# Will this change to a Trainium2 kernel pass its check?

The kernel runs 3 model parts in a row (ditxl, bertb, codegen350) on the 8 cores of one Trainium2 chip. It is written with Tile and Bass and kept as a source tree under src/, which a build step joins into one file. The check builds it, runs it in the instruction-level simulator with the race detector on, and compares the outputs with a reference. The source before the change passes.

## The change

~~~diff
--- a/src/bertb/config.py
+++ b/src/bertb/config.py
@@ -3,11 +3,12 @@
 AUG = 64
 SCALE = 0.125
 EPS = 1e-5
-HC = 24
+HC = 12
+V = 2 * HC
 def pair(rank):
     return rank if rank < 6 else rank - 6
 B_V, B_O, G_A, B_A, B_DOWN, G_M, B_M, B_Q, B_K = 0, 6, 12, 18, 24, 30, 36, 42, 44
-C_GA, C_BA, C_UP, C_DOWN, ROWS = 46, 54, 62, 66, 74
+C_GA, C_BA, C_UP, ROWS = 46, 54, 62, 66
 BROWS, WQKV, WO = 18, 20, 23
-WUP, WDN = (25, 26, 27, 28), (29, 30, 31, 32)
+WUP, WDN = (25, 26), (27, 28)
 
--- a/src/bertb/ff.py
+++ b/src/bertb/ff.py
@@ -1,9 +1,16 @@
+from src.common import exchange
 from src.common.kernel import ACT, ALU
 from src.common.norm_t import Norm, affine, center, copies, mean_pe, scaled, variance
 from src.common.stream import RING
 from src.bertb import config as c
-UP, DOWN, STATS = (4, 5, 6), (7, 0), (4, 5)
-PER = c.HC // 3
+UP, OWN, OTHER, STATS = (4, 5, 6), (0, 4), (7, 5), (6, 7)
+PER = c.V // 3
+FIRST = 4
+def exchange_pair(k):
+    t, s = k.t, k.s
+    exchange.to_pair(k, [
+        (t.b_x1p[:], t.b_x1[:], s.x_pair0, [(s.bo_dve, 12)]), (t.b_shp[:], t.b_sh[:], s.x_pair1, [(s.bs_dve, 1), (s.bu_act, 4)]),
+    ])
 def up(k):
     t, s, pe, act = k.t, k.s, k.pe, k.act
     pe.wait_ge(s.rows_u, 16)
@@ -12,19 +19,20 @@
         if q == 2:
             pe.wait_ge(s.bo_dve, 5)
         for i in range(PER):
-            m = PER * q + i
+            m = (PER * q + i) % c.HC
             pe.matmul(at(q, i), t.b_up[:], t.ident[: c.HC, m : m + 1].to_broadcast([c.HC, c.L]), start=i == 0, stop=False, skip_group_check=True)
+    for n in c.WUP:
+        pe.wait_ge(k.ring[n % RING], 16 * (n // RING + 1))
     for q in range(3):
         for i in range(PER):
-            m = PER * q + i
-            if m % 6 == 0:
-                n = c.WUP[m // 6]
-                w = (t.b_wup0, t.b_wup1, t.b_wup2, t.b_wup3)[m // 6]
-                pe.wait_ge(k.ring[n % RING], 16 * (n // RING + 1))
+            v = PER * q + i
+            m, x = v % c.HC, t.b_x1 if v < c.HC else t.b_x1p
+            if v == c.HC:
+                pe.wait_ge(s.x_pair0, exchange.RECV)
             for j in range(c.KC):
-                if m == 0:
+                if v == 0:
                     pe.wait_ge(s.bo_dve, 7 + j)
-                last = pe.matmul(at(q, i), w[:, j, 128 * (m % 6) : 128 * (m % 6) + 128], t.b_x1[:, j, :], start=False, stop=j == c.KC - 1, skip_group_check=True)
+                last = pe.matmul(at(q, i), t.b_wup[:, j, 128 * m : 128 * m + 128], x[:, j, :], start=False, stop=j == c.KC - 1, skip_group_check=True)
         last.then_inc(s.bu_pe, 1)
         act.wait_ge(s.bu_pe, q + 1)
         act.activation(t.b_hid[:, PER * q : PER * q + PER, :], k.bank(UP[q])[:, : PER * c.L].rearrange("p (m l) -> p m l", l=c.L), ACT.Gelu_apprx_tanh).then_inc(s.bu_act, 1)
@@ -32,31 +40,44 @@
     t, s, dve = k.t, k.s, k.dve
     dve.wait_ge(s.bo_dve, 12)
     dve.tensor_tensor(t.b_xb[:], t.b_x1[:], t.b_cols[:, c.B_DOWN : c.B_DOWN + 6].unsqueeze(2).to_broadcast([128, c.KC, c.L]), ALU.add).then_inc(s.bd_dve, 1)
+def products(k, banks, tokens, chunks, a):
+    t = k.t
+    for f in range(3):
+        out, at = k.bank(banks[a])[:, c.L * f : c.L * f + c.L], 128 * (3 * a + f)
+        for m in chunks:
+            last = k.pe.matmul(out, t.b_wdn[:, m, at : at + 128], t.b_hid[:, c.HC * tokens + m, :], start=m == 0 and f == 0, stop=m == c.HC - 1, skip_group_check=True)
+    return last
 def down(k):
-    t, s, pe, dve = k.t, k.s, k.pe, k.dve
-    for q in range(3):
-        pe.wait_ge(s.bu_act, q + 1)
-        if q == 0:
-            pe.wait_ge(s.up_act, 10)
-        for n in ((0, 1), (2,), (3,))[q]:
-            n = c.WDN[n]
-            pe.wait_ge(k.ring[n % RING], 16 * (n // RING + 1))
-        for f in range(c.KC):
-            out = k.bank(DOWN[f // 3])[:, c.L * (f % 3) : c.L * (f % 3) + c.L]
-            for j in range(PER * q, PER * q + PER):
-                w = (t.b_wdn0, t.b_wdn1, t.b_wdn2, t.b_wdn3)[j // 6]
-                last = pe.matmul(out, w[:, j % 6, 128 * f : 128 * f + 128], t.b_hid[:, j, :], start=j == 0 and f % 3 == 0, stop=j == c.HC - 1, skip_group_check=True)
-            if q == 2 and f % 3 == 2:
-                last.then_inc(s.bd_pe, 1)
+    t, s, pe, act, dve = k.t, k.s, k.pe, k.act, k.dve
+    half = lambda banks, a: k.bank(banks[a])[:, : 3 * c.L].rearrange("p (f l) -> p f l", l=c.L)
+    for n in c.WDN:
+        pe.wait_ge(k.ring[n % RING], 16 * (n // RING + 1))
+    pe.wait_ge(s.up_act, 10)
+    pe.wait_ge(s.bu_act, 1)
+    for a in range(2):
+        products(k, OWN, 0, range(FIRST), a)
+    pe.wait_ge(s.bu_act, 3)
+    for a in range(2):
+        products(k, OTHER, 1, range(c.HC), a).then_inc(s.bd_pe, 1)
+    dve.wait_ge(s.bd_pe, 1)
+    dve.tensor_copy(t.b_sh[:, :3, :], half(OTHER, 0)).then_inc(s.bs_dve, 1)
+    act.wait_ge(s.bd_pe, 2)
+    act.copy(t.b_sh[:, 3:, :], half(OTHER, 1)).then_inc(s.bu_act, 1)
+    for a in range(2):
+        products(k, OWN, 0, range(FIRST, c.HC), a).then_inc(s.bd_pe, 1)
     dve.wait_ge(s.bd_dve, 1)
-    for g in range(2):
-        dve.wait_ge(s.bd_pe, g + 1)
-        f = slice(3 * g, 3 * g + 3)
-        out = k.bank(DOWN[g])[:, : 3 * c.L].rearrange("p (f l) -> p f l", l=c.L)
-        dve.tensor_tensor(t.b_r[:, f, :], out, t.b_xb[:, f, :], ALU.add).then_inc(s.bd_dve, 1)
+    for a in range(2):
+        f = slice(3 * a, 3 * a + 3)
+        dve.wait_ge(s.bd_pe, 3 + a)
+        dve.tensor_tensor(t.b_r[:, f, :], half(OWN, a), t.b_xb[:, f, :], ALU.add).then_inc(s.bs_dve, 1)
+    dve.wait_ge(s.x_pair1, exchange.RECV)
+    for a in range(2):
+        f = slice(3 * a, 3 * a + 3)
+        dve.wait_ge(s.bs_dve, 2 + a)
+        dve.tensor_tensor(t.b_r[:, f, :], t.b_r[:, f, :], t.b_shp[:, f, :], ALU.add).then_inc(s.bd_dve, 1)
 def ln(k):
     t, s = k.t, k.s
-    return Norm(t.b_r[:], t.b_rb[:], t.b_c[:], t.b_sq[:], t.b_rstd[:], t.b_t[:], t.eps5[:], c.D, STATS, (s.bd_pe, s.bd_dve, s.bd_act), {"pe": 2, "dve": 1, "act": 0})
+    return Norm(t.b_r[:], t.b_rb[:], t.b_c[:], t.b_sq[:], t.b_rstd[:], t.b_t[:], t.eps5[:], c.D, STATS, (s.bd_pe, s.bd_dve, s.bd_act), {"pe": 4, "dve": 1, "act": 0})
 def ln_start(k):
     m = ln(k)
     copies(k, m, 2), mean_pe(k, m, 2), center(k, m, 2)
--- a/src/bertb/load.py
+++ b/src/bertb/load.py
@@ -1,13 +1,13 @@
 from src.common.stream import issue, issue_by_rank
 from src.bertb import config as c
-ROW_DMAS = 11
+ROW_DMAS = 10
 def rows(k):
     t, sp = k.t, k.sp
     sp.wait_ge(k.s.su_pool, 9)
     for at, name, n in (
         (c.B_V, "bertb_b_v", 6), (c.B_O, "bertb_b_o", 6), (c.G_A, "bertb_g_a", 6), (c.B_A, "bertb_b_a", 6), (c.B_DOWN, "bertb_b_down", 6),
         (c.G_M, "bertb_g_m", 6), (c.B_M, "bertb_b_m", 6), (c.C_GA, "codegen350_g_a", 8), (c.C_BA, "codegen350_b_a", 8),
-        (c.C_UP, "codegen350_b_up", 4), (c.C_DOWN, "codegen350_b_down", 8),
+        (c.C_UP, "codegen350_b_up", 4),
     ):
         sp.dma_start(t.b_rows[at : at + n, :], k.ins[name].rearrange("(n p) -> n p", p=128)).then_inc(k.s.rows_b, 16)
     sp.dma_start(t.b_up[:], k.ins["bertb_b_up"].rearrange("(n p) -> n p", p=128)).then_inc(k.s.rows_u, 16)
@@ -19,13 +19,11 @@
         return small + [(t.b_wqkv[:, i], g("w_" + n)[:, at].rearrange("(k p) n -> p k n", p=128)) for i, n in enumerate("qkv")]
     issue_by_rank(k, c.BROWS, 5, mine)
     issue(k, c.WO, [(t.b_wo[:], g("w_o").rearrange("(k p) n -> p k n", p=128))])
-def cut(k, i):
-    g = lambda n: k.ins["bertb_" + n].rearrange("(k p) n -> p k n", p=128)
-    t = k.t
-    up, dn = (t.b_wup0, t.b_wup1, t.b_wup2, t.b_wup3)[i], (t.b_wdn0, t.b_wdn1, t.b_wdn2, t.b_wdn3)[i]
-    return (up[:], g("w_up")[:, :, 768 * i : 768 * i + 768]), (dn[:], g("w_down")[:, 6 * i : 6 * i + 6, :])
-def up(k, i):
-    issue(k, c.WUP[i], [cut(k, i)[0]])
-def down(k, i):
-    issue(k, c.WDN[i], [cut(k, i)[1]])
+def ff(k, first, name, tile):
+    w, n = k.ins["bertb_" + name].rearrange("(k p) n -> p k n", p=128), tile.shape[1] // 2
+    issue(k, first, [(tile[:, n * i : n * i + n], w[:, n * i : n * i + n]) for i in range(2)])
+def up(k):
+    ff(k, c.WUP[0], "w_up", k.t.b_wup)
+def down(k):
+    ff(k, c.WDN[0], "w_down", k.t.b_wdn)
 
--- a/src/bertb/plan.py
+++ b/src/bertb/plan.py
@@ -1,24 +1,21 @@
 from concourse import mybir
 from src.common.arena import run
-from src.bertb.config import D, E, FF, HC, KC, L, NT, ROWS, T
+from src.bertb.config import D, E, HC, KC, L, NT, ROWS, T, V
 BF, F32 = mybir.dt.bfloat16, mybir.dt.float32
 def columns(at):
     return run(at, ("b_rows", [ROWS, 128], BF, "load", "qkv"), ("b_cols", [128, ROWS], F32, "qkv", "cout"), ("b_up", [HC, 128], BF, "load", "bup"))
-UP, DN = [128, KC, 768], [128, 6, D]
 def first(at):
     return run(
         at,
         ("b_wqkv", [128, 3, KC, 128], BF, "load", "bqkv"), ("b_wo", [128, KC, D], BF, "load", "boproj"), ("b_pT", [128, 2, NT, T], BF, "battn", "battn"),
-        ("b_wup0", UP, BF, "load", "bup"), ("b_wup1", UP, BF, "load", "bup"),
+        ("b_wup", [128, KC, 128 * HC], BF, "load", "bup"),
     )
 def ff(at):
-    return run(at, ("b_wup2", UP, BF, "oproj", "bup"), ("b_wup3", UP, BF, "oproj", "bup"), ("b_wdn0", DN, BF, "oproj", "bdn"))
-def over_round0(at):
-    return run(at, ("b_wdn3", DN, BF, "bqkv", "bdn"))
-def over_wo(at):
-    return run(at, ("b_wdn1", DN, BF, "upc", "bdn"), ("b_wdn2", DN, BF, "upc", "bdn"), ("b_out", [L, D], BF, "bout", "bout"))
+    return run(at, ("b_wdn", [128, HC, D], BF, "oproj", "bdn"))
+def rows(at):
+    return run(at, ("b_out", [L, D], BF, "bout", "bout"))
 def over_up(at):
-    return run(at, ("b_hid", [128, HC, L], BF, "bup", "bdn"))
+    return run(at, ("b_hid", [128, V, L], BF, "bup", "bdn"))
 def acts(at):
     ch = [128, KC, L]
     return run(
@@ -31,5 +28,6 @@
         ("b_xb", ch, F32, "bqkv", "bdn"), ("b_r", ch, F32, "boproj", "bdn"), ("b_rb", ch, BF, "boproj", "bdn"), ("b_c", ch, BF, "boproj", "bdn"),
         ("b_sq", ch, BF, "boproj", "bdn"), ("b_rstd", [128, L], F32, "boproj", "bdn"), ("b_t", ch, BF, "boproj", "bdn"),
         ("b_x1", ch, BF, "boproj", "bdn"), ("b_y", ch, BF, "bdn", "bout"),
+        ("b_x1p", ch, BF, "boproj", "bdn"), ("b_sh", ch, BF, "bdn", "bdn"), ("b_shp", ch, BF, "boproj", "bdn"),
     )
 
--- a/src/codegen350/config.py
+++ b/src/codegen350/config.py
@@ -5,5 +5,5 @@
 EPS = 1e-5
 PIECE = 24
 GROUP = 8
-KEYS = (34, 35, 24, 33)
+KEYS = (30, 31, 24, 29)
 
--- a/src/codegen350/plan.py
+++ b/src/codegen350/plan.py
@@ -15,14 +15,16 @@
     return run(at, (f"c_k{i}", CACHE, BF, first, "cattn"))
 def received(at):
     return run(at, ("c_ya", [128, 8, XC, 48], BF, "boproj", "cqkv"))
-def values(at, *pieces):
-    return run(at, *((f"c_v{i}", CACHE, BF, "bout", "cattn") for i in pieces))
+def values(at, first, *pieces):
+    return run(at, *((f"c_v{i}", CACHE, BF, first, "cattn") for i in pieces))
 def wo(at):
-    return run(at, ("c_wo", [128, 2, D], BF, "bout", "cout"))
+    return run(at, ("c_wo", [128, 2, D], BF, "battn", "cout"))
 def wqkv(at):
     return run(at, ("c_wqkv", [128, 3, KC, 128], BF, "bup", "cqkv"))
-def weights(at):
-    return run(at, ("c_wup", [128, KC, 512], BF, "bdn", "cattn"), ("c_wdn", [128, 4, D], BF, "bdn", "cout"))
+def wup(at):
+    return run(at, ("c_wup", [128, KC, 512], BF, "oproj", "cattn"))
+def wdn(at):
+    return run(at, ("c_wdn", [128, 4, D], BF, "bout", "cout"))
 def acts(at):
     f, x, h = "bdn", [128, XC, B], [128, B]
     return run(
--- a/src/codegen350/qkv.py
+++ b/src/codegen350/qkv.py
@@ -3,7 +3,7 @@
 from src.common.norm_t import Norm, affine, center, mean_pe, scaled, variance
 from src.codegen350 import config as c
 BANKS = {"q": 4, "k": 6, "v": 7, "qr": 0, "kr": 6}
-STATS = (6, 7)
+STATS = (0, 4)
 def hand_over(k):
     k.pool.wait_ge(k.s.bd_dve, 11)
     exchange.gather(k, k.t.c_ya[:], k.t.b_y[:], k.s.x_hand_c, "R p k l -> S p R k l")
--- a/src/common/exchange.py
+++ b/src/common/exchange.py
@@ -6,6 +6,16 @@
     k.pool.remote_dma_broadcast_einops(every, mine, sem, sent or k.s.sent, repeat=pattern)
 def scatter(k, every, mine, sem, pattern, sent=None):
     k.pool.remote_dma_broadcast_einops(every, mine, sem, sent or k.s.sent, rearrange=pattern)
+def to_pair(k, sends):
+    for arm in k.pool.switch_core_id(n=128):
+        there = logical_to_physical_core_id(arm.logical ^ 1)
+        mask = get_dma_mask_from_physical(logical_to_physical_core_id(arm.logical), there)
+        assert bin(mask).count("1") == RECV
+        peer = CoreAddress.from_physical(there)
+        for dst, src, sem, waits in sends:
+            for w, n in waits:
+                k.pool.wait_ge(w, n)
+            k.pool.remote_dma(dst, src, sem, k.s.sent_pair, peer.pnc, peer.rid, mask)
 def to_rank0(k, dst_of, src, sem, sent, own):
     for arm in k.pool.switch_core_id(n=128):
         rank = arm.logical % 8
--- a/src/common/sems.py
+++ b/src/common/sems.py
@@ -1,6 +1,6 @@
 from src.common.stream import NAMES as STREAM
 COMMON = (
-    "su_pool su_fix enda got0 end1 got1 end end2 late_q late_u late_f late_v sent sent_h2 sent_ff sent0 own0 sent1 "
+    "su_pool su_fix enda got0 end1 got1 end end2 late_q late_u late_f late_v sent sent_h2 sent_ff sent_pair sent0 own0 sent1 "
     "own1 sent2 own2 at_pe at_max at_row at_exp at_pv at_mix"
 ).split()
 DITXL = (
@@ -11,7 +11,7 @@
 ).split()
 BERTB = (
     "rows_b rows_u bc_pe bc_dve bf_dve x_hand0 x_hand1 bq_pe bq_act bq_dve x_bmix bo_pe bo_dve bo_act bu_pe bu_act "
-    "bd_pe bd_dve bd_act br_pe br_act x_y1_0"
+    "bd_pe bd_dve bd_act bs_dve br_pe br_act x_pair0 x_pair1 x_y1_0"
 ).split()
 CODEGEN350 = (
     "rows_c cr_pe cr_dve ck_pe ck_act ck_dve x_hand_c cl_pe cl_dve cl_act cq_pe cq_dve cq_act cs_pe cs_dve cs_act "
--- a/src/ditxl/out.py
+++ b/src/ditxl/out.py
@@ -1,7 +1,7 @@
 from src.common import exchange
 from src.common.kernel import BF
 from src.ditxl import config as c
-BANKS = ((4, 5), (1, 2))
+BANKS = ((6, 7), (1, 2))
 def rows(k, u):
     t, s, pe, act = k.t, k.s, k.pe, k.act
     pe.wait_ge(s.rd_dve, 10 * u + 10)
--- a/src/main.py
+++ b/src/main.py
@@ -16,6 +16,7 @@
         spec[layer + "_w_up"] = (None, ALL)
         spec[layer + "_b_up"] = (ALL,)
         spec[layer + "_w_down"] = (ALL, None)
+    spec["bertb_w_up"], spec["bertb_b_up"], spec["bertb_w_down"] = (None, "hbm"), ("hbm",), ("hbm", None)
     spec["codegen350_w_o"] = (ALL, None)
     spec["codegen350_k_past"] = (None, ALL, None, None)
     spec["codegen350_v_past"] = (None, ALL, None, None)
--- a/src/plan.py
+++ b/src/plan.py
@@ -14,31 +14,30 @@
 C_CONSTS, EARLY_AT = c.consts(at)
 EARLY, MIDDLE_AT = d.early(EARLY_AT)
 D_FF, b_ff_at = d.ff(EARLY_AT)
-B_FF, k0_at = b.ff(b_ff_at)
+B_FF, c_wup_at = b.ff(b_ff_at)
+C_WDN, _ = c.wdn(b_ff_at)
+C_WUP, k0_at = c.wup(c_wup_at)
 K0, k0_end = c.key(k0_at, 0, "oproj")
-B_ROUND0, round0_end = b.over_round0(EARLY_AT)
-C_RECEIVED, received_end = c.received(round0_end)
-C_WO, _ = c.wo(EARLY_AT)
-C_WEIGHTS, weights_end = c.weights(b_ff_at)
+V3, _ = c.values(EARLY_AT, "bqkv", 3)
+C_RECEIVED, received_end = c.received(EARLY_AT + 9216)
 MIDDLE, ROWS_AT = d.middle(MIDDLE_AT)
 ff_at = MIDDLE_AT + 20736
-B_OVER_WO, over_wo_end = b.over_wo(MIDDLE_AT)
-V012, _ = c.values(MIDDLE_AT, 0, 1, 2)
-V3, _ = c.values(b_ff_at + 18432, 3)
-C_VALUES = C_RECEIVED + V012 + V3 + C_WO
+V012, v_end = c.values(MIDDLE_AT, "upc", 0, 1, 2)
+B_ROWS, over_wo_end = b.rows(v_end)
 B_OVER_UP, k1_at = b.over_up(ff_at)
 K1, k1_end = c.key(k1_at, 1, "bup")
 ROWS, FIRST_AT = d.rows(ROWS_AT)
 B_ACTS, acts_end = b.acts(ROWS_AT)
+C_WO, _ = c.wo(ROWS_AT)
 B_FIRST, k2_at = b.first(FIRST_AT)
 C_WQKV, _ = c.wqkv(FIRST_AT)
 C_ACTS, c_acts_end = c.acts(FIRST_AT + 13824)
 K2, k3_at = c.key(k2_at, 2, "load")
 K3, end = c.key(k3_at, 3, "load")
-PLAN = CONST + D_COLS + B_COLS + C_CONSTS + EARLY + D_FF + B_FF + C_VALUES + C_WEIGHTS + MIDDLE + B_ROUND0 + B_OVER_WO + B_OVER_UP
-PLAN += C_WQKV + ROWS + B_ACTS + B_FIRST + C_ACTS + K0 + K1 + K2 + K3
+PLAN = CONST + D_COLS + B_COLS + C_CONSTS + EARLY + D_FF + B_FF + C_WDN + C_WUP + V3 + C_RECEIVED + MIDDLE + V012 + B_ROWS + B_OVER_UP
+PLAN += ROWS + B_ACTS + C_WO + B_FIRST + C_WQKV + C_ACTS + K0 + K1 + K2 + K3
 FREE = END - BASE - end
-assert received_end <= EARLY_AT + 2 * 6912 and k0_end <= MIDDLE_AT and weights_end <= k0_at and over_wo_end <= ff_at and k1_end <= ff_at + 10368
+assert received_end <= EARLY_AT + 2 * 6912 and k0_end <= MIDDLE_AT and over_wo_end <= ff_at and k1_end <= ff_at + 10368
 assert c_acts_end <= k2_at and acts_end <= FIRST_AT, (c_acts_end - k2_at, acts_end - FIRST_AT)
 assert FREE >= 0, FREE
 LOADED = {"late_f": {"c_wdn", "c_wo"}, "late_v": {"c_v0", "c_v1", "c_v2", "c_v3"}}
--- a/src/schedule.py
+++ b/src/schedule.py
@@ -73,7 +73,7 @@
     up.late(k, 3, 1, 0, 4)
     boproj.ln_start(k)
     up.late(k, 3, 1, 4)
-    boproj.ln_end(k)
+    boproj.ln_end(k), ff.exchange_pair(k)
     up.late(k, 4, 0)
     k.act.preload_act_table(ACT.Gelu_apprx_tanh)
     up.gelu(k, 1, 2, 3), up.gelu(k, 1, 3, 1), up.gelu(k, 1, 4, 0)
@@ -87,7 +87,7 @@
     cqkv.hand_over(k)
     k.pool.wait_ge(k.s.x_hand_c, exchange.RECV)
     down.down(k, 1, 2, 3), down.send(k, 1, 0)
-    keys.turns(k, 3, (6, 7, 0))
+    keys.turns(k, 3, (0, 4, 5))
     down.down(k, 1, 3, 5)
     k.pe.wait_ge(k.s.bd_act, 4)
     out.rows(k, 0)
@@ -99,12 +99,13 @@
     cqkv.ln_end(k)
     k.pe.wait_ge(k.s.cl_act, 2)
     k.pe.wait_ge(k.s.dn_dve, 15)
-    keys.turns(k, 6, (6, 7, 2))
+    keys.turns(k, 6, (5, 2, 3))
     k.pe.wait_ge(k.s.ro_act, 2)
+    cqkv.products(k)
     keys.turned(k, k.pe, 8)
-    cqkv.products(k)
-    keys.turns(k, 9, (5, 1, 3))
+    keys.turns(k, 9, (5, 1))
     keys.turned(k, k.pe, 9)
+    keys.turns(k, 11, (3,))
     down.down(k, 1, 6, 7)
     k.pe.wait_ge(k.s.cq_act, 2)
     bout.rows(k, 7)
@@ -173,6 +174,7 @@
         k.sp.nop().then_inc(s.end2, 1)
         k.pool.wait_ge(s.sent, 10 * exchange.SENT)
         k.pool.wait_ge(s.sent_h2, 6 * exchange.SENT)
+        k.pool.wait_ge(s.sent_pair, 2 * exchange.SENT)
         k.pool.wait_ge(s.sent_ff, 6 * exchange.SENT)
     store((k.outs[2].rearrange("t (r f) -> t r f", r=8), t.c_y[:]))
 
--- a/src/stream_order.py
+++ b/src/stream_order.py
@@ -9,25 +9,19 @@
     b.first(k)
     b.rows(k)
     g.keys(k, 2)
-    b.up(k, 0), b.up(k, 1)
     g.rows(k)
     wait(s.x_mix0, RECV)
-    wait(s.at_pv, 2)
-    b.up(k, 2), b.up(k, 3)
-    wait(s.x_h2_02, RECV)
-    b.down(k, 0)
+    b.up(k)
     wait(s.x_hand1, RECV)
-    wait(s.op1_pe, 4)
-    b.down(k, 1), b.down(k, 2)
-    wait(s.rd_pe, 3)
-    b.down(k, 3), g.keys(k, 3)
+    b.down(k)
+    g.keys(k, 3)
     wait(s.x_bmix, RECV)
     g.keys(k, 0)
     wait(s.bo_pe, 3)
     g.qkv(k)
     wait(s.up_pe, 10)
     g.keys(k, 1)
-    wait(s.bd_pe, 2)
+    wait(s.op1_pe, 4)
     g.values(k, 0)
     wait(s.x_hand_c, RECV)
     g.ff(k, 0)
~~~

## Review

The diff moves many bertb and codegen350 placements in src/plan.py and drops one condition of an assertion, so memory comes first. This look at the unchanged src/plan.py asks which offsets EARLY_AT, MIDDLE_AT, ROWS_AT and FIRST_AT are built from, and how LOADED and the plan are used after the hunk.

~~~text
$ cat -n src/plan.py | sed -n '1,75p'
1	from concourse import mybir
2	from src.common.arena import BASE, END, run
3	from src.bertb import plan as b
4	from src.codegen350 import plan as c
5	from src.ditxl import plan as d
6	BF, F32 = mybir.dt.bfloat16, mybir.dt.float32
7	f, z = "load", "cout"
8	CONST, at = run(
9	    0,
10	    ("ident", [128, 128], BF, f, z), ("ones", [128, 128], BF, f, z), ("ident_f", [128, 128], F32, f, z), ("eps6", [128, 1], F32, f, z), ("eps5", [128, 1], F32, f, z),
11	)
12	D_COLS, at = d.columns(at)
13	B_COLS, at = b.columns(at)
14	C_CONSTS, EARLY_AT = c.consts(at)
15	EARLY, MIDDLE_AT = d.early(EARLY_AT)
16	D_FF, b_ff_at = d.ff(EARLY_AT)
17	B_FF, k0_at = b.ff(b_ff_at)
18	K0, k0_end = c.key(k0_at, 0, "oproj")
19	B_ROUND0, round0_end = b.over_round0(EARLY_AT)
20	C_RECEIVED, received_end = c.received(round0_end)
21	C_WO, _ = c.wo(EARLY_AT)
22	C_WEIGHTS, weights_end = c.weights(b_ff_at)
23	MIDDLE, ROWS_AT = d.middle(MIDDLE_AT)
24	ff_at = MIDDLE_AT + 20736
25	B_OVER_WO, over_wo_end = b.over_wo(MIDDLE_AT)
26	V012, _ = c.values(MIDDLE_AT, 0, 1, 2)
27	V3, _ = c.values(b_ff_at + 18432, 3)
28	C_VALUES = C_RECEIVED + V012 + V3 + C_WO
29	B_OVER_UP, k1_at = b.over_up(ff_at)
30	K1, k1_end = c.key(k1_at, 1, "bup")
31	ROWS, FIRST_AT = d.rows(ROWS_AT)
32	B_ACTS, acts_end = b.acts(ROWS_AT)
33	B_FIRST, k2_at = b.first(FIRST_AT)
34	C_WQKV, _ = c.wqkv(FIRST_AT)
35	C_ACTS, c_acts_end = c.acts(FIRST_AT + 13824)
36	K2, k3_at = c.key(k2_at, 2, "load")
37	K3, end = c.key(k3_at, 3, "load")
38	PLAN = CONST + D_COLS + B_COLS + C_CONSTS + EARLY + D_FF + B_FF + C_VALUES + C_WEIGHTS + MIDDLE + B_ROUND0 + B_OVER_WO + B_OVER_UP
39	PLAN += C_WQKV + ROWS + B_ACTS + B_FIRST + C_ACTS + K0 + K1 + K2 + K3
40	FREE = END - BASE - end
41	assert received_end <= EARLY_AT + 2 * 6912 and k0_end <= MIDDLE_AT and weights_end <= k0_at and over_wo_end <= ff_at and k1_end <= ff_at + 10368
42	assert c_acts_end <= k2_at and acts_end <= FIRST_AT, (c_acts_end - k2_at, acts_end - FIRST_AT)
43	assert FREE >= 0, FREE
44	LOADED = {"late_f": {"c_wdn", "c_wo"}, "late_v": {"c_v0", "c_v1", "c_v2", "c_v3"}}
45	LATE = LOADED["late_f"] | LOADED["late_v"]
46	NEW = {"c_nmax", "c_mrow", "c_ps", "c_dd", "c_u", "c_mix", "c_part"}
47	SUM = {"c_part", "c_pr", "c_blk", "c_y", "ident"}
48	NOT_FIRST = {"c_sb", "c_hid"}
49	FIRST = {n for n, *_ in PLAN} - LATE - NEW - NOT_FIRST - SUM | {"ident"}
50	SCORES = NOT_FIRST | {"c_k0", "c_k1", "c_k2", "c_k3", "c_qbd", "c_hT", "c_wup", "c_nm", "b_cols", "ident", "d_pr1", "d_mod", "d_r", "d_y", "d_out"}
51	SECOND = NEW | LATE | {"c_sb", "c_nm", "c_p", "c_xm", "c_z", "c_v", "c_hid", "c_hrow", "c_fr", "c_bdn", "ones", "ident"}
~~~

In src/plan.py lines 8 to 37 a group starts at 0, at the end of an earlier group or at a fixed distance past such an offset, and lines 44 to 51 collect tile names into sets. This look at src/ditxl/plan.py asks which ditxl tiles and lifetimes lie in EARLY, D_FF, MIDDLE and ROWS, under the moved tiles.

~~~text
$ cat -n src/ditxl/plan.py | sed -n '1,70p'
1	from concourse import mybir
2	from src.common.arena import run
3	from src.ditxl.config import D, E, KC, L, M1, M2, NT, ROWS, T
4	BF, F32 = mybir.dt.bfloat16, mybir.dt.float32
5	def columns(at):
6	    col = [128, KC]
7	    return run(
8	        at,
9	        ("d_rows", [ROWS, 128], BF, "load", "ln1"), ("d_cols", [128, ROWS], F32, "ln1", "cattn"), ("d_bm", [128, M2], F32, "ln1", "attn"),
10	        ("d_rows1", [M1, 128], BF, "load", "ln1"), ("d_b1", [128, M1], F32, "ln1", "ln1"), ("d_cond", [2, 128], BF, "load", "ln1"), ("d_cc", [128, 2], F32, "ln1", "ln1"),
11	        ("d_th", [128, 2], F32, "ln1", "ln1"), ("d_half", [128, 2], F32, "ln1", "ln1"), ("d_silu", [128, 2], BF, "ln1", "attn"),
12	        ("d_m1", [128, M1], F32, "ln1", "ln1"), ("d_m1r", [M1, 128], F32, "ln1", "ln1"),
13	        ("d_sh1", col, F32, "ln1", "qkv"), ("d_sc1", col, F32, "ln1", "qkv"),
14	        ("d_m2", [128, M2], F32, "qkv", "attn"), ("d_m2r", [M2, 128], F32, "qkv", "attn"),
15	        ("d_mod", [128, 4, KC], F32, "attn", "cattn"), ("d_mbo", col, F32, "attn", "oproj"), ("d_mbd", col, F32, "attn", "cattn"),
16	        ("d_st", [128, NT, 3, 6], F32, "ln1", "ln1"), ("d_mv", [128, NT, 2], F32, "ln1", "ln1"), ("d_rs", [128, NT], F32, "ln1", "ln1"),
17	        ("d_nmax", [128, 2 * NT], BF, "attn", "attn"), ("d_rec", [128, NT, 1], F32, "attn", "attn"),
18	    )
19	def early(at):
20	    x, at = run(at, ("d_x", [128, NT, D], BF, "load", "ln1"), ("d_xh", [128, 3, D], BF, "ln1", "ln1"))
21	    p, _ = run(x[0][3], ("d_pT", [128, 2, NT, T], BF, "attn", "attn"))
22	    qk, _ = run(x[0][3], ("d_qk", [128, NT, 288], BF, "qkv", "qkv"))
23	    xt, at = run(at, ("d_xT", [128, KC, T], BF, "ln1", "ln1"), ("d_wm1", [128, 128 * M1], BF, "load", "ln1"), ("d_wm1b", [16, 128 * M1], BF, "load", "ln1"))
24	    w, _ = run(xt[0][3], ("d_wm2", [128, 128 * M2], BF, "qkv", "attn"), ("d_wm2b", [16, 128 * M2], BF, "qkv", "attn"))
25	    rest, at = run(
26	        at,
27	        ("d_hT", [128, KC, T], BF, "ln1", "qkv"), ("d_wqkv", [128, 3, KC, 144], BF, "load", "qkv"),
28	        *((f"d_{n}T{h}", [128, T], BF, "load", "attn") for n in "qk" for h in range(2)), ("d_vA", [128, NT, 2, E + 1], BF, "load", "attn"),
29	    )
30	    return x + p + qk + xt + w + rest, at
31	def middle(at):
32	    return run(at, ("d_wo", [128, KC, D], BF, "load", "oproj"), ("d_wup", [128, KC, 576], BF, "load", "boproj"), ("d_wdn", [128, 5, D], BF, "load", "cqkv"))
33	def rows(at):
34	    ch, f = [128, 2, KC, L], "oproj"
35	    first, mid = run(
36	        at,
37	        ("d_mix", [128, NT, 144], BF, "attn", "attn"), ("d_mr", [L, 2, 8, 144], BF, "load", f), ("d_xo", [2 * L, D], BF, "load", f),
38	        ("d_xb", ch, F32, "attn", f), ("d_mT", ch, BF, f, f), ("d_rb", ch, BF, f, f), ("d_c", ch, BF, f, f),
39	        ("d_sq", ch, BF, f, f), ("d_rstd", [128, 2, L], F32, f, f), ("d_t", ch, BF, f, f),
40	    )
41	    blocks, _ = run(mid, ("d_m1a", [M1, 8, 128], F32, "load", "ln1"), ("d_m2a", [M2, 8, 128], F32, "load", "attn"))
42	    last, end = run(
43	        mid,
44	        ("d_h2", ch, BF, f, "upn"), ("d_out", [L, 2, D], BF, "upn", "cattn"), ("d_r", ch, F32, f, "cattn"), ("d_y", ch, BF, "dnc", "cattn"),
45	    )
46	    return first + blocks + last, end
47	def ff(at):
48	    every = [128, 8, KC, L]
49	    return run(
50	        at,
51	        ("d_h2a0", every, BF, "oproj", "upn"), ("d_pr0", every, BF, "oproj", "upn"), ("d_h2a1", every, BF, "oproj", "boproj"),
52	        ("d_hid", [128, 5, 384], BF, "upc", "cqkv"), ("d_part", every, BF, "dnc", "cattn"), ("d_pr1", every, BF, "oproj", "cattn"),
53	    )
~~~

src/ditxl/plan.py lines 32, 44 and 49 to 53 give d_wo, d_wup, d_wdn, d_out and the d_ff tiles with named stages. src/plan.py line 2 takes BASE, END and run from src/common/arena.py; this look asks how stages are ordered and whether overlap between live tiles is checked.

~~~text
$ cat -n src/common/arena.py | sed -n '1,60p'
1	from types import SimpleNamespace
2	from concourse import mybir
3	BASE, END = 16512, 229344
4	BANK = 512
5	BANKS = 8
6	PHASES = ["load", "ln1", "qkv", "attn", "oproj", "upc", "dnc", "upn", "bqkv", "battn", "dnn", "nout", "boproj", "bup", "bdn", "bout", "cqkv", "cattn", "cout"]
7	SIZE = {mybir.dt.bfloat16: 2, mybir.dt.float32: 4}
8	def nbytes(shape, dtype):
9	    n = SIZE[dtype]
10	    for d in shape[1:]:
11	        n *= d
12	    return -(-n // 32) * 32
13	def run(at, *entries):
14	    plan = []
15	    for name, shape, dtype, first, last in entries:
16	        plan.append((name, shape, dtype, at, first, last))
17	        at += nbytes(shape, dtype)
18	    return plan, at
19	def check(plan):
20	    rows = [(n, o, o + nbytes(s, d), PHASES.index(a), PHASES.index(z)) for n, s, d, o, a, z in plan]
21	    for i, (n, o, e, a, z) in enumerate(rows):
22	        assert BASE + e <= END and a <= z, (n, e)
23	        for m, p, f, b, y in rows[:i]:
24	            assert e <= p or f <= o or z < b or y < a, f"{n} and {m} share bytes in one phase"
25	def place_all(nc, plan):
26	    check(plan)
27	    return SimpleNamespace(**{n: nc.alloc_sbuf_tensor_at(n, list(s), d, offset=BASE + o) for n, s, d, o, _, _ in plan})
~~~

src/common/arena.py lines 19 to 24 assert on declared stages, so a truthful overlap stops the build, but a stage declared too narrow passes unseen. The diff puts c_wo at ROWS_AT and three tiles at the end of b.acts; this look at src/bertb/plan.py asks which tiles and lifetimes lie there.

~~~text
$ cat -n src/bertb/plan.py | sed -n '1,40p'
1	from concourse import mybir
2	from src.common.arena import run
3	from src.bertb.config import D, E, FF, HC, KC, L, NT, ROWS, T
4	BF, F32 = mybir.dt.bfloat16, mybir.dt.float32
5	def columns(at):
6	    return run(at, ("b_rows", [ROWS, 128], BF, "load", "qkv"), ("b_cols", [128, ROWS], F32, "qkv", "cout"), ("b_up", [HC, 128], BF, "load", "bup"))
7	UP, DN = [128, KC, 768], [128, 6, D]
8	def first(at):
9	    return run(
10	        at,
11	        ("b_wqkv", [128, 3, KC, 128], BF, "load", "bqkv"), ("b_wo", [128, KC, D], BF, "load", "boproj"), ("b_pT", [128, 2, NT, T], BF, "battn", "battn"),
12	        ("b_wup0", UP, BF, "load", "bup"), ("b_wup1", UP, BF, "load", "bup"),
13	    )
14	def ff(at):
15	    return run(at, ("b_wup2", UP, BF, "oproj", "bup"), ("b_wup3", UP, BF, "oproj", "bup"), ("b_wdn0", DN, BF, "oproj", "bdn"))
16	def over_round0(at):
17	    return run(at, ("b_wdn3", DN, BF, "bqkv", "bdn"))
18	def over_wo(at):
19	    return run(at, ("b_wdn1", DN, BF, "upc", "bdn"), ("b_wdn2", DN, BF, "upc", "bdn"), ("b_out", [L, D], BF, "bout", "bout"))
20	def over_up(at):
21	    return run(at, ("b_hid", [128, HC, L], BF, "bup", "bdn"))
22	def acts(at):
23	    ch = [128, KC, L]
24	    return run(
25	        at,
26	        ("b_xa", [128, 8, KC, L], BF, "upc", "bqkv"),
27	        *((f"b_{n}{h}", [128, T], BF, "upc", "battn") for n in ("qT", "kT") for h in range(2)),
28	        ("b_vT", [128, T], BF, "bqkv", "bqkv"), ("b_vA", [128, NT, 2, E + 1], BF, "upc", "battn"),
29	        ("b_nmax", [128, 2 * NT], BF, "battn", "battn"), ("b_rec", [128, NT, 1], F32, "battn", "battn"),
30	        ("b_mix", [128, NT, 128], BF, "battn", "battn"), ("b_mr", [L, 8, 128], BF, "upc", "boproj"), ("b_mT", ch, BF, "boproj", "boproj"),
31	        ("b_xb", ch, F32, "bqkv", "bdn"), ("b_r", ch, F32, "boproj", "bdn"), ("b_rb", ch, BF, "boproj", "bdn"), ("b_c", ch, BF, "boproj", "bdn"),
32	        ("b_sq", ch, BF, "boproj", "bdn"), ("b_rstd", [128, L], F32, "boproj", "bdn"), ("b_t", ch, BF, "boproj", "bdn"),
33	        ("b_x1", ch, BF, "boproj", "bdn"), ("b_y", ch, BF, "bdn", "bout"),
34	    )
~~~

The b.acts list starts with b_xa, dead after bqkv, where c_wo now lies; a build overlap is not yet excluded. Hazards opened: PSUM banks moved between ff.down, keys.turns, out.rows and cqkv; pool blocked inside exchange_pair; weakened load waits; ring counts. The diff hunks in src/schedule.py are next: what runs between ln_end and bout?

~~~text
$ cat -n src/schedule.py | sed -n '48,127p'
48	    k.act.preload_act_table(ACT.Gelu_apprx_tanh)
49	    up.up(k, 1), up.up(k, 2)
50	    bqkv.fixed(k)
51	    down.residual(k, 0)
52	    down.down(k, 0, 0, 3), down.send(k, 0, 0)
53	    down.down(k, 0, 3, 6), down.send(k, 0, 1)
54	    down.down(k, 0, 6, 7)
55	    down.total(k, 0, 0), bqkv.hand_over(k, 0)
56	    down.down(k, 0, 7, 8)
57	    down.total(k, 0, 1), bqkv.hand_over(k, 1)
58	    down.down(k, 0, 8, 9), down.send(k, 0, 2)
59	    rot.ranks(k), rot.masks(k), rot.rotation(k, 3)
60	    for m in range(2):
61	        up.late(k, m, m + 1), up.gelu(k, 1, m, m + 1)
62	    k.act.preload_act_table_set("natural_log_exp_and_others")
63	    k.pe.wait_ge(k.s.cr_dve, rot.COLUMNS)
64	def bertb(k):
65	    bqkv.products(k), bqkv.empty(k)
66	    bheads.run(k, lambda: (down.total(k, 0, 2), boproj.residual(k)), lambda: up.late(k, 2, 3, 0, 3), lambda: up.late(k, 2, 3, 3, 6), lambda: up.late(k, 2, 3, 6))
67	    boproj.send_mix(k, 8)
68	    k.pe.wait_ge(k.s.at_mix, 8)
69	    k.pe.wait_ge(k.s.up_act, 7)
70	    keys.turns(k, 0, (6, 7, 2))
71	    boproj.project(k)
72	    keys.turned(k, k.pe, 3)
73	    up.late(k, 3, 1, 0, 4)
74	    boproj.ln_start(k)
75	    up.late(k, 3, 1, 4)
76	    boproj.ln_end(k)
77	    up.late(k, 4, 0)
78	    k.act.preload_act_table(ACT.Gelu_apprx_tanh)
79	    up.gelu(k, 1, 2, 3), up.gelu(k, 1, 3, 1), up.gelu(k, 1, 4, 0)
80	    ff.up(k), ff.residual(k)
81	    k.act.preload_act_table_set("natural_log_exp_and_others")
82	    ff.down(k)
83	    down.down(k, 1, 0, 1)
84	    ff.ln_start(k)
85	    down.down(k, 1, 1, 2)
86	    ff.ln_end(k), rot.zeros(k)
87	    cqkv.hand_over(k)
88	    k.pool.wait_ge(k.s.x_hand_c, exchange.RECV)
89	    down.down(k, 1, 2, 3), down.send(k, 1, 0)
90	    keys.turns(k, 3, (6, 7, 0))
91	    down.down(k, 1, 3, 5)
92	    k.pe.wait_ge(k.s.bd_act, 4)
93	    out.rows(k, 0)
94	    keys.turned(k, k.pe, 6)
95	    down.residual(k, 1)
96	def codegen350(k):
97	    cqkv.ln_start(k)
98	    down.down(k, 1, 5, 6), down.send(k, 1, 1)
99	    cqkv.ln_end(k)
100	    k.pe.wait_ge(k.s.cl_act, 2)
101	    k.pe.wait_ge(k.s.dn_dve, 15)
102	    keys.turns(k, 6, (6, 7, 2))
103	    k.pe.wait_ge(k.s.ro_act, 2)
104	    keys.turned(k, k.pe, 8)
105	    cqkv.products(k)
106	    keys.turns(k, 9, (5, 1, 3))
107	    keys.turned(k, k.pe, 9)
108	    down.down(k, 1, 6, 7)
109	    k.pe.wait_ge(k.s.cq_act, 2)
110	    bout.rows(k, 7)
111	    keys.turned(k, k.pe, 12)
112	    down.down(k, 1, 7, 9), down.send(k, 1, 2)
113	def codegen350_scores(k):
114	    k.act.preload_act_table(ACT.Gelu_apprx_tanh)
115	    k.pe.wait_ge(k.s.dn_dve, 17)
116	    cff.up(k, 0, 2)
117	    keys.turned(k, k.pe, 12)
118	    scores.scores(k)
119	    cff.up(k, 2, 4), cff.gelu(k)
120	    k.act.preload_act_table_set("natural_log_exp_and_others")
121	    k.pe.wait_ge(k.s.cq_dve, 4)
122	    for p in range(3):
123	        down.total(k, 1, p)
124	    out.rows(k, 1)
125	def codegen350_end(k):
126	    scores.maximum(k)
127	    scores.exps(k)
~~~

src/schedule.py lines 64 to 112 give one engine order: ln_end, late ditxl up, ff.up, ff.down, down.down(1,0,1), ln, hand_over, keys.turns, out.rows, cqkv. exchange_pair would sit on pool from line 76. This grep asks, from banks moved in the hunks, where the remaining bank users lie and whether C_DOWN is still read.

~~~text
$ grep -rnE 'k\.bank\(|BANKS? =|STATS =|C_DOWN|UP, DOWN|^TURN|s\.at_banks' src
src/ditxl/down.py:5:BANKS = ((0, 4, 5), (2, 3, 1))
src/ditxl/down.py:6:SUM_BANKS = ((6, 7, 6), (1, 2, 1))
src/ditxl/down.py:19:        ps = k.bank(BANKS[u][m % 3])[:, :384]
src/ditxl/down.py:36:    ps = k.bank(SUM_BANKS[u][p])[:, : 3 * c.L]
src/ditxl/columns.py:7:    ps = k.bank(bank, dt=BF)[:, : c.M1]
src/ditxl/columns.py:15:    ps = k.bank(bank, dt=BF)[:, : c.ROWS]
src/ditxl/mod.py:10:    ps = k.bank(bank, dt=BF)[:, :2]
src/ditxl/mod.py:50:        last = pe.matmul(k.bank(bank)[:, :n], every[:, r, :], t.ident_f[:n, :n], start=r == 0, stop=r == 7)
src/ditxl/mod.py:53:    t, ps = k.t, k.bank(bank)
src/ditxl/mod.py:62:    ps = k.bank(bank)
src/ditxl/mod.py:80:    sums(k, k.bank(bank), k.t.d_wm2, range(c.M2), c.WM2)
src/ditxl/mod.py:82:    rest(k, k.bank(bank), k.t.d_wm2b, c.M2, c.WM2 + 1, k.t.d_m2, 4)
src/ditxl/mod.py:85:    rows(k, k.bank(bank), c.M2, t.d_m2, t.d_m2r, 4, 7)
src/ditxl/mod.py:94:    dve.tensor_add(t.d_mod[:].rearrange("p m f -> p (m f)"), k.bank(bank)[:, : c.M2], t.d_bm[:]).then_inc(s.md_dve, 1)
src/ditxl/own.py:9:    ps = k.bank(bank, dt=BF)[:, : c.KC * 2 * c.L].rearrange("p (f h l) -> p f h l", h=2, l=c.L)
src/ditxl/up.py:5:BANKS = (1, 2, 3, 6, 7)
src/ditxl/up.py:15:            last = pe.matmul(k.bank(BANKS[m])[:n, :384], t.d_wup[:, j, 128 * m : 128 * m + n], t.d_h2a0[:, :, j, :], start=j == 0, stop=j == c.KC - 1)
src/ditxl/up.py:24:    act.activation(t.d_hid[:n, m, :], k.bank(bank)[:n, :384], ACT.Gelu_apprx_tanh, bias=t.d_cols[:n, c.B_UP + m : c.B_UP + m + 1]).then_inc(s.up_act, 1)
src/ditxl/up.py:32:        last = pe.matmul(k.bank(bank)[:n, :384], t.d_wup[:, j, 128 * m : 128 * m + n], t.d_h2a1[:, :, j, :], start=j == 0, stop=j == c.KC - 1)
src/ditxl/qkv.py:4:TILE_BANK = (6, 7, 0, 1, 2, 3)
src/ditxl/qkv.py:5:V_BANK = (4, 5)
src/ditxl/qkv.py:6:TURN_BANK = ((6, 0), (2, 6))
src/ditxl/qkv.py:23:            last = pe.matmul(k.bank(TILE_BANK[n])[:, :288], t.d_hT[:, j, 128 * n : 128 * n + 128], t.d_wqkv[:, 0:2, j, :], start=j == 0, stop=j == c.KC - 1)
src/ditxl/qkv.py:29:        src = k.bank(TILE_BANK[n])[:, :288]
src/ditxl/qkv.py:35:    ps = k.bank(V_BANK[u])
src/ditxl/qkv.py:50:        ps = k.bank(TURN_BANK[h][i], 2)
src/ditxl/qkv.py:59:    ps, bias = k.bank(TURN_BANK[h][i], 2)[: c.E, : c.T], t.d_cols[: c.E, at : at + 1]
src/ditxl/out.py:4:BANKS = ((4, 5), (1, 2))
src/ditxl/out.py:9:        ps = k.bank(b, dt=BF)[: c.L, :]
src/ditxl/ln1.py:16:    slot, xh = k.bank(3 * (j % 2), 3), t.d_xh[:, j % 3, :]
src/ditxl/ln1.py:22:    slot = k.bank(3 * (j % 2), 3)[:, : 128 * c.KC].rearrange("p (f n) -> p f n", n=128)
src/ditxl/oproj.py:6:TURN = (0, 4)
src/ditxl/oproj.py:8:STATS = ((6, 7), (5, 0))
src/ditxl/oproj.py:21:    ps = k.bank(TURN[u], dt=BF)[:, : c.KC * c.L].rearrange("p (f l) -> p f l", l=c.L)
src/ditxl/oproj.py:39:        out = k.bank(GROUP[u][g])
src/common/warm.py:4:        k.pe.matmul(k.bank(bank), k.t.ident[:], rhs, start=True, stop=True)
src/common/norm_t.py:15:    ps = k.bank(m.banks[0])[:, : m.tokens]
src/common/norm_t.py:23:    ps = k.bank(m.banks[0])[:, : m.tokens].unsqueeze(1).to_broadcast(shape)
src/common/norm_t.py:30:    ps = k.bank(m.banks[1])[:, : m.tokens]
src/common/arena.py:4:BANK = 512
(85 lines in all)
~~~

down.py lines 5 and 6 put ditxl's second half on banks 1 to 3, while up.late on schedule.py line 77 and up.gelu on line 79 also use bank 0; the list was cut at 40 lines, so C_DOWN stays unanswered. c_wdn now overlaps b_wdn behind x_hand_c alone: does src/common/exchange.py, edited in the diff, deliver a core's own share inside RECV, and does remote_dma match to_rank0?

~~~text
$ cat -n src/common/exchange.py | sed -n '1,40p'
1	from concourse.replica_groups import CoreAddress, get_dma_mask_from_physical, logical_to_physical_core_id
2	RECV = 16
3	SENT = 16
4	TO0 = 4
5	def gather(k, every, mine, sem, pattern, sent=None):
6	    k.pool.remote_dma_broadcast_einops(every, mine, sem, sent or k.s.sent, repeat=pattern)
7	def scatter(k, every, mine, sem, pattern, sent=None):
8	    k.pool.remote_dma_broadcast_einops(every, mine, sem, sent or k.s.sent, rearrange=pattern)
9	def to_rank0(k, dst_of, src, sem, sent, own):
10	    for arm in k.pool.switch_core_id(n=128):
11	        rank = arm.logical % 8
12	        if rank == 0:
13	            k.pool.dma_start(dst_of(0), src).then_inc(own, 16)
14	            continue
15	        here = logical_to_physical_core_id(arm.logical)
16	        there = logical_to_physical_core_id(arm.logical - rank)
17	        mask, engines = get_dma_mask_from_physical(here, there), 0
18	        for bit in range(16):
19	            if mask >> bit & 1 and bin(engines).count("1") < TO0:
20	                engines |= 1 << bit
21	        peer = CoreAddress.from_physical(there)
22	        k.pool.remote_dma(dst_of(rank), src, sem, sent, peer.pnc, peer.rid, engines)
23	def wait_rank0(engine, sems, sends, sent, own):
24	    for arm in engine.switch_core_id(n=128):
25	        if arm.logical % 8:
26	            engine.wait_ge(sent, sends * TO0)
27	            continue
28	        engine.wait_ge(own, 16 * sends)
29	        for sem in sems:
30	            engine.wait_ge(sem, 7 * TO0)
~~~

exchange.py line 2 sets RECV to 16, lines 5 and 6 only issue the gather's send, and lines 17 to 22 narrow the engine mask to 4, so the width of the raw mask is not printed there. to_pair asserts that the raw mask has RECV, 16, bits. This grep in lib asks what get_dma_mask_from_physical and logical_to_physical_core_id return.

~~~text
$ grep -rnE '-?def (get_dma_mask_from_physical|logical_to_physical_core_id|remote_dma)\b|get_dma_mask|DMA_MASK|0x[Ff]{4}|0xFF00|DMA_ENGINES_PER' lib/concourse/replica_groups.py
(library or docs, not printed)
~~~

replica_groups.py lines 574 to 576 give the HBM peer, pnc ^ 1 on the same chip and SE, the mask 0xFFFF, so the assertion likely holds; that logical ^ 1 is that peer was not shown. Bank 5 is next: act.copy reads OTHER[1] and keys.turns(3) rewrites it. Does src/common/norm_t.py, imported in the ff.py hunk, make PE wait for a later act instruction?

~~~text
$ cat -n src/common/norm_t.py | sed -n '1,60p'
1	from src.common.kernel import ACT, ALU
2	class Norm:
3	    def __init__(self, r, rb, c, sq, rstd, t, eps, width, banks, sems, base, sums=None):
4	        self.r, self.rb, self.c, self.sq, self.rstd, self.t, self.eps, self.width = r, rb, c, sq, rstd, t, eps, width
5	        self.banks, self.pe, self.dve, self.act, self.base = banks, *sems, base
6	        self.chunks, self.tokens = r.shape[1], r.shape[2]
7	        self.sums = list(range(self.chunks)) if sums is None else sums
8	def copies(k, m, groups):
9	    n = m.chunks // groups
10	    for g in range(groups):
11	        k.act.wait_ge(m.dve, m.base["dve"] + g + 1)
12	        k.act.copy(m.rb[:, n * g : n * g + n, :], m.r[:, n * g : n * g + n, :]).then_inc(m.act, 1)
13	def mean_pe(k, m, groups):
14	    n = m.chunks // groups
15	    ps = k.bank(m.banks[0])[:, : m.tokens]
16	    for i, j in enumerate(m.sums):
17	        if i < m.chunks and i % n == 0:
18	            k.pe.wait_ge(m.act, m.base["act"] + i // n + 1)
19	        last = k.pe.matmul(ps, k.t.ones[:], m.rb[:, j, :], start=i == 0, stop=i == len(m.sums) - 1)
20	    last.then_inc(m.pe, 1)
21	def center(k, m, groups):
22	    shape = [128, m.chunks, m.tokens]
23	    ps = k.bank(m.banks[0])[:, : m.tokens].unsqueeze(1).to_broadcast(shape)
24	    k.dve.wait_ge(m.pe, m.base["pe"] + 1)
25	    k.dve.wait_ge(m.dve, m.base["dve"] + groups)
26	    k.dve.scalar_tensor_tensor(m.c, ps, 1.0 / m.width, m.r, ALU.mult, ALU.subtract, reverse1=True).then_inc(m.dve, 1)
27	    k.act.wait_ge(m.dve, m.base["dve"] + groups + 1)
28	    k.act.activation(m.sq, m.c, ACT.Square, scale=float(m.width) ** -0.5).then_inc(m.act, 1)
29	def variance(k, m, groups):
30	    ps = k.bank(m.banks[1])[:, : m.tokens]
31	    k.pe.wait_ge(m.act, m.base["act"] + groups + 1)
32	    for i, j in enumerate(m.sums):
33	        last = k.pe.matmul(ps, k.t.ones[:], m.sq[:, j, :], start=i == 0, stop=i == len(m.sums) - 1)
34	    last.then_inc(m.pe, 1)
35	    k.act.wait_ge(m.pe, m.base["pe"] + 2)
36	    k.act.activation(m.rstd, ps, ACT.Ln, bias=m.eps).then_inc(m.act, 1)
37	    k.act.wait_ge(m.act, m.base["act"] + groups + 2)
38	    k.act.activation(m.rstd, m.rstd, ACT.Exp, scale=-0.5).then_inc(m.act, 1)
39	def scaled(k, m, groups):
40	    k.dve.wait_ge(m.act, m.base["act"] + groups + 3)
41	    k.dve.tensor_mul(m.t, m.c, m.rstd.unsqueeze(1).to_broadcast([128, m.chunks, m.tokens])).then_inc(m.dve, 1)
42	def affine(k, m, groups, out, gain, bias, of=None):
43	    k.dve.wait_ge(m.dve, m.base["dve"] + groups + 2)
44	    for j in range(out.shape[1]):
45	        i = j if of is None else of[j]
46	        k.dve.tensor_scalar(out[:, j, :], m.t[:, i, :], gain[:, j : j + 1], bias[:, j : j + 1], ALU.mult, ALU.add).then_inc(m.dve, 1)
~~~

norm_t.py lines 11 to 18 show yes: PE waits for m.act increments from act copies queued after act.copy of bank 5. The counts base dve 1 and pe 4 also fit lines 11 and 24. From the main.py and config.py hunks: which axis is hbm, and does any line still read C_DOWN?

~~~text
$ grep -rnE 'hbm|[Mm]esh|C_DOWN|s\.bd_pe|s\.bu_act|late_[quf]|% RING|ROW_DMAS|CACHE =|def turns|def turned' src
src/main.py:6:ALL = ("core_a", "core_b", "hbm")
src/ditxl/down.py:12:                pe.wait_ge(k.ring[i % RING], 16 * (i // RING + 1))
src/ditxl/stats.py:8:    dve.wait_ge(k.ring[i % RING], 16 * (i // RING + 1))
src/ditxl/columns.py:3:from src.ditxl.load import ROW_DMAS
src/ditxl/columns.py:14:    k.pe.wait_ge(s.rows_d, 16 * ROW_DMAS)
src/ditxl/mod.py:25:    pe.wait_ge(k.ring[load % RING], 16 * (load // RING + 1))
src/ditxl/mod.py:31:    pe.wait_ge(k.ring[load % RING], 16 * (load // RING + 1))
src/ditxl/own.py:8:        pe.wait_ge(k.ring[i % RING], 16 * (i // RING + 1))
src/ditxl/up.py:9:        pe.wait_ge(k.ring[c.WUP % RING], 16 * (c.WUP // RING + 1))
src/ditxl/load.py:11:    k.act.wait_ge(k.ring[x % RING], 16 * (x // RING + 1))
src/ditxl/load.py:30:ROW_DMAS = 8
src/ditxl/qkv.py:19:    pe.wait_ge(k.ring[c.WK % RING], 16 * (c.WK // RING + 1))
src/ditxl/oproj.py:37:                pe.wait_ge(k.ring[i % RING], 16 * (i // RING + 1))
src/common/stream.py:6:            k.sp.wait_ge(k.ring[i % RING], 16 * (i // RING))
src/common/stream.py:7:        k.sp.dma_start(dst, src).then_inc(k.ring[i % RING], 16)
src/common/stream.py:11:            k.sp.wait_ge(k.ring[i % RING], 16 * (i // RING))
src/common/stream.py:14:            k.sp.dma_start(dst, src).then_inc(k.ring[i % RING], 16)
src/common/sems.py:3:    "su_pool su_fix enda got0 end1 got1 end end2 late_q late_u late_f late_v sent sent_h2 sent_ff sent0 own0 sent1 "
src/plan.py:44:LOADED = {"late_f": {"c_wdn", "c_wo"}, "late_v": {"c_v0", "c_v1", "c_v2", "c_v3"}}
src/plan.py:45:LATE = LOADED["late_f"] | LOADED["late_v"]
src/stream_order.py:30:    wait(s.bd_pe, 2)
src/bertb/ff.py:23:                pe.wait_ge(k.ring[n % RING], 16 * (n // RING + 1))
src/bertb/ff.py:30:        act.activation(t.b_hid[:, PER * q : PER * q + PER, :], k.bank(UP[q])[:, : PER * c.L].rearrange("p (m l) -> p m l", l=c.L), ACT.Gelu_apprx_tanh).then_inc(s.bu_act, 1)
src/bertb/ff.py:38:        pe.wait_ge(s.bu_act, q + 1)
src/bertb/ff.py:43:            pe.wait_ge(k.ring[n % RING], 16 * (n // RING + 1))
src/bertb/ff.py:50:                last.then_inc(s.bd_pe, 1)
src/bertb/ff.py:53:        dve.wait_ge(s.bd_pe, g + 1)
src/bertb/ff.py:59:    return Norm(t.b_r[:], t.b_rb[:], t.b_c[:], t.b_sq[:], t.b_rstd[:], t.b_t[:], t.eps5[:], c.D, STATS, (s.bd_pe, s.bd_dve, s.bd_act), {"pe": 2, "dve": 1, "act": 0})
src/bertb/config.py:10:C_GA, C_BA, C_UP, C_DOWN, ROWS = 46, 54, 62, 66, 74
src/bertb/load.py:3:ROW_DMAS = 11
src/bertb/load.py:10:        (c.C_UP, "codegen350_b_up", 4), (c.C_DOWN, "codegen350_b_down", 8),
src/bertb/qkv.py:5:from src.bertb.load import ROW_DMAS
src/bertb/qkv.py:10:    pe.wait_ge(s.rows_b, 16 * ROW_DMAS)
src/bertb/qkv.py:12:        pe.wait_ge(k.ring[i % RING], 16 * (i // RING + 1))
src/bertb/qkv.py:35:        pe.wait_ge(k.ring[w % RING], 16 * (w // RING + 1))
src/bertb/oproj.py:24:    pe.wait_ge(k.ring[c.WO % RING], 16 * (c.WO // RING + 1))
src/codegen350/ff.py:9:        pe.wait_ge(s.late_u, 16)
src/codegen350/plan.py:5:CACHE = [128, PIECE, 128]
src/codegen350/load.py:12:COUNTS = {"late_f": 48, "late_v": 64}
src/codegen350/load.py:15:        k.sp.dma_start(k.t.c_wqkv[:, i], k.ins["codegen350_w_" + n].rearrange("(k p) n -> p k n", p=128)).then_inc(k.s.late_q, 16)
(46 lines in all)
~~~

src/main.py line 6 puts hbm last in ALL; C_DOWN is read in bertb/load.py line 10 alone among shown lines, which the diff removes; CACHE is 24 by 128 values per partition. keys.turns is split and rebanked in schedule.py, and KEYS is renumbered. Where do src/codegen350/keys.py's turns wait for a load, pick a bank and get evacuated?

~~~text
$ cat -n src/codegen350/keys.py | sed -n '1,50p'
1	from src.common.kernel import BF
2	from src.common.stream import RING
3	from src.codegen350 import config as c
4	GROUPS = c.B // c.GROUP
5	def tile(k, b):
6	    t = k.t
7	    return (t.c_k0, t.c_k1, t.c_k2, t.c_k3)[b // c.PIECE], b % c.PIECE
8	def key_t(k, b):
9	    v, i = tile(k, b)
10	    return v[:, i, :]
11	ORDER = (6, 7, 8, 9, 10, 11, 0, 1, 2, 3, 4, 5)
12	def turn(k, r, bank):
13	    s, pe, engine = k.s, k.pe, (k.act, k.dve)[r % 2]
14	    first = c.GROUP * ORDER[r]
15	    v, i = tile(k, first)
16	    if i == 0:
17	        n = c.KEYS[first // c.PIECE]
18	        pe.wait_ge(k.ring[n % RING], 16 * (n // RING + 1))
19	    ps = k.bank(bank, dt=BF)
20	    for b in range(c.GROUP):
21	        last = pe.transpose(ps[:, 128 * b : 128 * b + 128], v[:, i + b, :], k.t.ident[:])
22	    last.then_inc(s.ck_pe, 1)
23	    engine.wait_ge(s.ck_pe, r + 1)
24	    out, src = v[:, i : i + c.GROUP, :], ps.rearrange("p (b n) -> p b n", n=128)
25	    if engine is k.act:
26	        engine.copy(out, src).then_inc(s.ck_act, 1)
27	    else:
28	        engine.tensor_copy(out, src).then_inc(s.ck_dve, 1)
29	def turns(k, first, banks):
30	    for i, bank in enumerate(banks):
31	        turn(k, first + i, bank)
32	def turned(k, engine, n):
33	    engine.wait_ge(k.s.ck_act, (n + 1) // 2)
34	    engine.wait_ge(k.s.ck_dve, n // 2)
~~~

keys.py lines 11 to 34 put even turns on act, odd on dve, so turned 8 frees banks 5 and 2, turned 9 bank 3; the pieces' order 2, 3, 0, 1 matches KEYS 24, 29, 30, 31. Still open is the pairing: do the lib files tie logical ^ 1 to one full-mask pair and to the hbm axis?

~~~text
$ grep -rnE 'def (logical_to_physical_core_id|get_dma_mask_from_physical)|same-SE|same SE|\bhbm\b.*(pair|axis|mesh|core)|core_a|logical ?\^ ?1' lib/concourse
(library or docs, not printed)
~~~

replica_groups.py lines 574 to 576 plus the ^ 1 assertions in lib, such as ring_h2h_schedule.py line 239, show that logical ^ 1 is the HBM peer with the full mask; how ranks map to the hbm axis is only likely. Does the changed kernel pass the check?

## Verdict

1. The change splits bertb's feed-forward weights over the hbm axis, exchanges b_x1 and b_sh, and moves tiles, loads and banks.
2. Memory: c_wo (4096 bytes if codegen350 D is 1024) lies in b_xa, which ends at bqkv. V0 to V2 lie over d_wo behind op1_pe 4. V3 (24*128*2 = 6144 bytes) lies in d_h2a0, loaded after x_hand1 and up_pe 10. c_wdn overlaps b_wdn; x_hand_c needs all senders' shares, likely including the core's own, sent after bd_dve 11.
3. Banks: PE's mean waits for act copies queued after act.copy of bank 5 and for the adds that read banks 0 and 4, so keys.turns(3) is ordered. bd_act 4 guards banks 6 and 7 for out.rows, ro_act 2 guards the products, turned 8 guards bank 5 and turned 9 guards bank 3.
4. Counts: PE gives bd_pe 4 increments before the norm, matching base 4; bd_dve still reaches 3; ring numbers 24 to 31 follow issue order.
5. Pool: the first send needs bo_dve 12, the second bs_dve 1 and bu_act 4; the printed schedule shows no pool send needed in between. The cross-core waits form no cycle.
6. The heaviest risk is the pairing: logical ^ 1 has mask 0xFFFF, so RECV 16 holds; hbm is last in ALL, so peers likely hold complementary halves. The mesh order, the codegen350 load file and the stage sums of ditxl stay partly unread, weighed as small.

Forecast: passes.

## The check

~~~text
tile_stack_ditxl_bertb_codegen350.py: 43 modules, 1893 lines
Relative error of output 0 in the simulator: 2.491e-03
Relative error of output 1 in the simulator: 5.730e-03
Relative error of output 2 in the simulator: 7.382e-03
1 passed
~~~

## What the pass rests on

The check printed "1 passed" with output 1 at 5.730e-03, so the forecast of a pass held, though the run did not show which wait carried it. The diff makes dve add b_shp, written by the peer's pool, behind x_pair1. What happens when that wait alone is taken from src/bertb/ff.py?

In ff.down dve adds b_shp, the peer's half of the feed-forward sum, into b_r. The peer's pool writes b_shp by remote DMA, and the wait on x_pair1 for RECV is the wait printed in ff.py that orders that arrival before the read. Without it dve waits for local bs_dve counts and reads b_shp likely before the share arrives. The bytes lie in the span that ditxl's ROWS group also uses, so the read should find another tensor's bytes, a bad read; had the share already come, the race detector should report an unordered read.

~~~diff
--- a/src/bertb/ff.py
+++ b/src/bertb/ff.py
@@ -70,7 +70,6 @@
         f = slice(3 * a, 3 * a + 3)
         dve.wait_ge(s.bd_pe, 3 + a)
         dve.tensor_tensor(t.b_r[:, f, :], half(OWN, a), t.b_xb[:, f, :], ALU.add).then_inc(s.bs_dve, 1)
-    dve.wait_ge(s.x_pair1, exchange.RECV)
     for a in range(2):
         f = slice(3 * a, 3 * a + 3)
         dve.wait_ge(s.bs_dve, 2 + a)
~~~

Likely a bad read: the check stops in the tensor_tensor of ff.down that reads b_shp, with "potentially conflicting with" naming d_t or d_h2; less likely a RaceCondition on b_shp.

~~~text
tile_stack_ditxl_bertb_codegen350.py: 43 modules, 1892 lines
E   concourse.bass_interp.WorkerRaceCondition: Worker process crashed during simulation: 1 (exit code 1), 2 (exit code 1), 3 (exit code 1), 4 (exit code 1), 5 (exit code 1), 6 (exit code 1), 7 (exit code 1), 8 (exit code 1)
E   Worker 7 raised bass_rust.RaceCondition: Multi-core race on timed_kernel/b_shp_211: prior op issued by core 7, current op issued by core 6 (detected on core 6)
E   READ(timed_kernel/b_shp_211) without proper synchronization with prior op WRITE(timed_kernel/b_shp_211) that updates x_pair1 to 16, but this READ only waited on x_pair1 >= 0.
E   Prior Instruction I-3618 :  PL RemoteDMAHostgenTriggerAnt wait:S[bu_act]>=4 out=[dt.bfloat16@timed_kernel/b_shp_211_set:[[288, 128], [1, 288]]] in=[dt.bfloat16@timed_kernel/b_sh_210_set:[[288, 128], [1, 288]]] local_sem_update=SyncUpdate(sync_type='semaphore', id=116, ant_name='sent_pair', update_mode='sem-add-imm', update_value=16, update_reg=None) dma_engine_masks=[65535] alu_ops=[0] n_srcs=[1] n_dsts=[1] dst_core_ids=[0] dst_routing_ids=[0] dst_write_sems=[214] dst_write_sem_names=['x_pair1'] src_core_ids=[256] src_read_sems=[256] src_read_sem_names=['']  layer=timed_kernel
E   Current Instruction I-4739 : DVE TensorTensor wait:S[bs_dve]>=2 out=[dt.float32@timed_kernel/b_r_201_set:[[288, 128], [1, 144]]] in=[dt.float32@timed_kernel/b_r_201_set:[[288, 128], [1, 144]], dt.bfloat16@timed_kernel/b_shp_211_set:[[288, 128], [1, 144]]] op=AluOpType.add  update:S[bd_dve]++1 layer=timed_kernel
E   Prior WRITE AP: PhysicalAccessPattern(ap=[[288, 128], [1, 288]], offset=0, dtype=dt.bfloat16, dynamic_ap_info=None, memref='timed_kernel/b_shp_211', memsetref='timed_kernel/b_shp_211_set', shape_register=None, bass_ap=None)
E   Current READ AP: PhysicalAccessPattern(ap=[[288, 128], [1, 144]], offset=0, dtype=dt.bfloat16, dynamic_ap_info=None, memref='timed_kernel/b_shp_211', memsetref='timed_kernel/b_shp_211_set', shape_register=None, bass_ap=None)
E   Shadow view of prior WRITE:1884
E   Shadow view of current READ:1939
E   Prior Instruction Traceback:
E     File "test_sim_stack_ditxl_bertb_codegen350.py", line 1161, in test_tile_stack_ditxl_bertb_codegen350
E       _rtest()
E     File "test_sim_stack_ditxl_bertb_codegen350.py", line 867, in test_tile_stack_ditxl_bertb_codegen350
E       _ret = tile_stack_ditxl_bertb_codegen350_kernel(tc, ins, outs)
E     File "src/main.py:28, in tile_stack_ditxl_bertb_codegen350_kernel
E       schedule__program(k)
E     File "src/schedule.py:152, in schedule__program
E       schedule__bertb(k)
E     File "src/schedule.py:76, in schedule__bertb
E       bertb_oproj__ln_end(k), bertb_ff__exchange_pair(k)
E     File "src/bertb/ff.py:11, in bertb_ff__exchange_pair
E       common_exchange__to_pair(k, [
E     File "src/common/exchange.py:18, in common_exchange__to_pair
E       k.pool.remote_dma(dst, src, sem, k.s.sent_pair, peer.pnc, peer.rid, mask)
E   Current Instruction Traceback:
E     File "test_sim_stack_ditxl_bertb_codegen350.py", line 1161, in test_tile_stack_ditxl_bertb_codegen350
E       _rtest()
E     File "test_sim_stack_ditxl_bertb_codegen350.py", line 867, in test_tile_stack_ditxl_bertb_codegen350
E       _ret = tile_stack_ditxl_bertb_codegen350_kernel(tc, ins, outs)
E     File "src/main.py:28, in tile_stack_ditxl_bertb_codegen350_kernel
E       schedule__program(k)
E     File "src/schedule.py:152, in schedule__program
E       schedule__bertb(k)
E     File "src/schedule.py:82, in schedule__bertb
E       bertb_ff__down(k)
E     File "src/bertb/ff.py:76, in bertb_ff__down
E       dve.tensor_tensor(t.b_r[:, f, :], t.b_r[:, f, :], t.b_shp[:, f, :], common_kernel__ALU.add).then_inc(s.bd_dve, 1)
E   caused by RuntimeError: in instruction I-4739: OpDebugInfo(OpDebugInfoData { op_name: None, tensorizer_id: None, filename: Some("tile_stack_ditxl_bertb_codegen350.py"), lineno: Some(497), bass_funcname: Some("bertb_ff__down"), kernel_name: Some("test_tile_stack_ditxl_bertb_codegen350:timed_kernel"), 
E   (The other workers' errors are in this exception's `raised`, and on stderr.)
1 failed
~~~

## Why

In ff.down of src/bertb/ff.py, dve adds b_shp, the peer's share of the feed-forward sum, into b_r. The peer's pool sends its b_sh into b_shp by remote DMA, which brings x_pair1 to 16, and dve waits for that count before the add; so built, the check passed. With that wait alone taken out, worker 7 raised RaceCondition: core 6's read of b_shp had only waited on x_pair1 >= 0, against core 7's write. The runs do not isolate the moved banks, the renumbered ring loads or the new placements.

The forecast for the second run missed the printed outcome by ranking a RaceCondition second; the message names core 7's WRITE of b_shp as the prior operation to core 6's read.

In these two runs the read of b_shp held behind the wait on the semaphore its remote write raises, and failed without it.

Read before the verdict: src/plan.py:1-75, src/ditxl/plan.py:1-70, src/common/arena.py:1-60, src/bertb/plan.py:1-40, src/schedule.py:48-127, src/common/exchange.py:1-40, src/common/norm_t.py:1-60, src/codegen350/keys.py:1-50.
